# Will this change to a Trainium2 kernel pass its check?

The kernel runs 3 model parts in a row (unet, mamba780, pythia1b) on the 8 cores of one Trainium2 chip. It is written with Tile and Bass and kept as a source tree under src/, which a build step joins into one file. The check builds it, runs it in the instruction-level simulator with the race detector on, and compares the outputs with a reference. The source before the change passes.

## The change

~~~diff
--- a/src/mamba/prep.py
+++ b/src/mamba/prep.py
@@ -1,7 +1,8 @@
 from concourse import mybir
-from src.common.norm import rsqrt
+from src.common.norm import rsqrt_act
+from src.common.tables import LOGS, preload
 from src.common.warm import busy
-from src.mamba.config import CH, EPS, OWN, POS
+from src.mamba.config import CH, OWN, POS
 from src.mamba.plan import G_A
 ALU = mybir.AluOpType
 ACT = mybir.ActivationFunctionType
@@ -11,6 +12,7 @@
     nc, a = k.nc, k.arena
     T, A, V = nc.tensor, nc.scalar, nc.vector
     y0, h, ss, rs, junk, col, res, ident = [a[f"y0.{i}"] for i in range(3)], *(a["ma." + n] for n in ("h", "ss", "rs", "junk", "col", "res")), a["ident"]
+    preload(k, LOGS)
     def squares(i):
         s.act.chain(A)
         s.act.up(A.activation(out=junk[:, 0:CUT], in_=y0[i][:, 0:CUT], func=ACT.Square, accum_out=ss[:, i, 0:1]))
@@ -50,26 +52,27 @@
     s.act.hold(V, squared)
     s.dve.chain(V)
     s.dve.up(V.tensor_reduce(out=rs[:, :], in_=ss[:, :, :], axis=mybir.AxisListType.X, op=ALU.add))
-    s.dve.hold(nc.gpsimd)
-    rsqrt(k, s, rs[:, :], rs[:, :], EPS, 1.0 / CH)
-    s.pool.owns(rs)
+    s.dve.hold(A)
+    rsqrt_act(k, s, rs[:, :], rs[:, :], 1.0 / CH)
+    s.act.owns(rs)
     keep(2)
     keep(3)
-    s.pe.hold(V, kept)
-    tail = a.half(RES)[:, 0:320].rearrange("p (c t) -> p c t", t=32)
-    s.dve.up(V.tensor_copy(out=res[:, 0:10, :], in_=tail[:, :, 8:32]))
-    s.dve.up(V.tensor_copy(out=res[:, 10:12, :], in_=tail[:, 0:2, 8:32]))
+    def residual():
+        s.pe.hold(V, kept)
+        tail = a.half(RES)[:, 0:320].rearrange("p (c t) -> p c t", t=32)
+        s.dve.up(V.tensor_copy(out=res[:, 0:10, :], in_=tail[:, :, 8:32]))
+        s.dve.up(V.tensor_copy(out=res[:, 10:12, :], in_=tail[:, 0:2, 8:32]))
     s.dve.owns(res, junk, ss)
     for c in (s.pe, s.act, s.dve):
         c.owns(*y0)
     s.pe.owns(ident)
     s.act.owns(col, junk, ss)
     s.dve.owns(col)
-    return [ready[c] for c in range(OWN)]
+    return [ready[c] for c in range(OWN)], residual
 def scale(k, s):
     nc, a = k.nc, k.arena
     V, T, dg, rs = nc.vector, nc.tensor, a["ma.dg"], a["ma.rs"]
-    s.pool.hold(V)
+    s.act.hold(V)
     for i in range(3):
         n = s.dve.up(V.tensor_scalar(out=dg[:, i, :], in0=a["eye"][:, :], scalar1=rs[:, i : i + 1], scalar2=None, op0=ALU.mult))
     s.dve.hold(T, n)
--- a/src/mamba/project.py
+++ b/src/mamba/project.py
@@ -70,7 +70,7 @@
             for head in (2 * m, 2 * m + 1):
                 decay.spread(k, s, head, ready, spent)
         gated, faded, zs, turned = {}, {}, [], {}
-        tiles = prep.run(k, s)
+        tiles, residual = prep.run(k, s)
         preload(k, SOFTPLUS)
         matmuls(wu, 128 * PUT, tiles)
         projected = decay.project(k, s)
@@ -82,6 +82,7 @@
         keep()
         scale(x[:, 0, :])
         ready = split()
+        residual()
         convolve(PUT, True)
         scale(x[:, 1, :])
         matmuls(wu, 0)
~~~

## Review

The diff moves the rsqrt of prep.run from Pool to the scalar engine and delays two copies into res. The first look opens src/mamba/prep.py, the file with the first hunks: what surrounds the rsqrt, the reads of a.half(RES) and the holds in scale?

~~~text
$ cat -n src/mamba/prep.py | sed -n '1,80p'
1	from concourse import mybir
2	from src.common.norm import rsqrt
3	from src.common.warm import busy
4	from src.mamba.config import CH, EPS, OWN, POS
5	from src.mamba.plan import G_A
6	ALU = mybir.AluOpType
7	ACT = mybir.ActivationFunctionType
8	RES, SCALE = 5, 6
9	CUT = 768
10	def run(k, s):
11	    nc, a = k.nc, k.arena
12	    T, A, V = nc.tensor, nc.scalar, nc.vector
13	    y0, h, ss, rs, junk, col, res, ident = [a[f"y0.{i}"] for i in range(3)], *(a["ma." + n] for n in ("h", "ss", "rs", "junk", "col", "res")), a["ident"]
14	    def squares(i):
15	        s.act.chain(A)
16	        s.act.up(A.activation(out=junk[:, 0:CUT], in_=y0[i][:, 0:CUT], func=ACT.Square, accum_out=ss[:, i, 0:1]))
17	        s.act.chain(A)
18	        s.act.up(A.activation(out=junk[:, 0:256], in_=y0[i][:, 0:256], func=ACT.Square, accum_out=ss[:, i, 1:2]))
19	        x = y0[i][:, CUT:1280]
20	        s.dve.chain(V)
21	        s.dve.up(V.scalar_tensor_tensor(out=junk[:, CUT:1280], in0=x, scalar=1.0, in1=x, op0=ALU.mult, op1=ALU.mult, accum_out=ss[:, i, 2:3]))
22	    for i in range(3):
23	        for c in range(10):
24	            at = 384 * (c % 2) + 128 * i
25	            ins = T.transpose(out=a.half(c // 2)[:, at : at + 128], in_=y0[i][:, 128 * c : 128 * c + 128], identity=ident[:, :])
26	        turned = s.pe.up(ins)
27	        if i < 2:
28	            busy(k, s, 3)
29	            squares(i)
30	    for c in range(10):
31	        ins = T.transpose(out=a.half(RES)[:, 32 * c : 32 * c + 32], in_=y0[2][96:128, 128 * c : 128 * c + 128], identity=ident[96:128, 96:128])
32	    kept, ready = s.pe.up(ins), {}
33	    busy(k, s, 2)
34	    squares(2)
35	    s.pe.hold(A, turned)
36	    s.pe.hold(V, turned)
37	    def keep(b):
38	        if b == 0:
39	            ready[0] = ready[1] = s.dve, s.dve.up(V.tensor_copy(out=h[:, 0:2, :], in_=a.half(0)[:, 0 : 2 * POS].rearrange("p (c t) -> p c t", t=POS)))
40	        for c in (2 * b, 2 * b + 1) if b else ():
41	            src, gain = a.half(b)[:, 384 * (c % 2) : 384 * (c % 2) + POS], col[:, G_A + c : G_A + c + 1]
42	            if b < 4:
43	                ready[c] = s.dve, s.dve.up(V.tensor_scalar(out=h[:, c, :], in0=src, scalar1=gain, scalar2=None, op0=ALU.mult))
44	            else:
45	                ready[c] = s.act, s.act.up(A.activation(out=h[:, c, :], in_=src, func=ACT.Copy, scale=gain))
46	    squared = s.act.n
47	    keep(4)
48	    keep(0)
49	    keep(1)
50	    s.act.hold(V, squared)
51	    s.dve.chain(V)
52	    s.dve.up(V.tensor_reduce(out=rs[:, :], in_=ss[:, :, :], axis=mybir.AxisListType.X, op=ALU.add))
53	    s.dve.hold(nc.gpsimd)
54	    rsqrt(k, s, rs[:, :], rs[:, :], EPS, 1.0 / CH)
55	    s.pool.owns(rs)
56	    keep(2)
57	    keep(3)
58	    s.pe.hold(V, kept)
59	    tail = a.half(RES)[:, 0:320].rearrange("p (c t) -> p c t", t=32)
60	    s.dve.up(V.tensor_copy(out=res[:, 0:10, :], in_=tail[:, :, 8:32]))
61	    s.dve.up(V.tensor_copy(out=res[:, 10:12, :], in_=tail[:, 0:2, 8:32]))
62	    s.dve.owns(res, junk, ss)
63	    for c in (s.pe, s.act, s.dve):
64	        c.owns(*y0)
65	    s.pe.owns(ident)
66	    s.act.owns(col, junk, ss)
67	    s.dve.owns(col)
68	    return [ready[c] for c in range(OWN)]
69	def scale(k, s):
70	    nc, a = k.nc, k.arena
71	    V, T, dg, rs = nc.vector, nc.tensor, a["ma.dg"], a["ma.rs"]
72	    s.pool.hold(V)
73	    for i in range(3):
74	        n = s.dve.up(V.tensor_scalar(out=dg[:, i, :], in0=a["eye"][:, :], scalar1=rs[:, i : i + 1], scalar2=None, op0=ALU.mult))
75	    s.dve.hold(T, n)
76	    for i in range(3):
77	        ins = T.matmul(a.bank[SCALE][:, 128 * i : 128 * i + 128], lhsT=a["ones32"][:, :], rhs=dg[:, i, :], start=True, stop=True)
78	    n = s.pe.up(ins)
79	    def evacuate():
80	        s.pe.hold(V, n)
~~~

prep.run fills a.half(5) on the tensor engine, copies it to res on vector and then calls s.dve.owns(res, junk, ss); scale waits on s.pool. Hazards now open: overwrite of half 5 before the late copies, ownership of res recorded before its write, s.act counting, and EPS dropped. From the project.py hunks: what runs between prep.run and residual()?

~~~text
$ cat -n src/mamba/project.py | sed -n '1,80p'
1	from concourse import mybir
2	from src.common.pe import group
3	from src.common.tables import EXP, SILU, SOFTPLUS, preload
4	from src.mamba import decay, mix, plan, prep
5	from src.mamba.config import GET, OWN, POS, PUT, TAPS, VAL
6	ALU = mybir.AluOpType
7	ACT = mybir.ActivationFunctionType
8	PROJ, FIRST = (0, 1), 7
9	SLOT = {PUT: 1, GET: 2, 0: 0}
10	def run(k):
11	    nc, a = k.nc, k.arena
12	    T, A, V, col = nc.tensor, nc.scalar, nc.vector, a["ma.col"]
13	    h, wu, wz, R, x, acc, uc, sg, link, fade, diag, up = (a["ma." + n] for n in ("h", "wu", "wz", "R", "x", "acc", "uc", "sg", "link", "fade", "diag", "up"))
14	    with k.sections.open("ma.project") as s:
15	        banks, freed, mixed, soft, spent = [], [], {}, {}, []
16	        def matmuls(w, at, tiles=None):
17	            n = len(banks)
18	            bank = a.bank[PROJ[n % 2] if n else FIRST]
19	            if n >= 2:
20	                s.dve.hold(T, freed[n - 2])
21	            for c in range(OWN):
22	                if tiles:
23	                    line, count = tiles[c]
24	                    line.hold(T, count)
25	                ins = T.matmul(bank[:, 0:POS], lhsT=w[:, c, at : at + 128], rhs=h[:, c, :], start=c == 0, stop=c == OWN - 1)
26	            banks.append((bank[:, 0:POS], s.pe.up(ins)))
27	        def scale(out):
28	            bank, n = banks[len(freed)]
29	            s.pe.hold(V, n)
30	            freed.append(s.dve.up(V.tensor_tensor(out=out, in0=bank, in1=R[:, :], op=ALU.mult)))
31	        def convolve(m, scaled=False):
32	            u, out, tap = x[:, len(mixed) % 2, :], acc[:, SLOT[m], :], lambda j: col[:, plan.tap(m, j) : plan.tap(m, j) + 1]
33	            if not scaled:
34	                s.dve.hold(V, list(mixed.values())[-2])
35	                scale(u)
36	            s.dve.hold(V, freed[len(mixed)])
37	            s.dve.up(V.tensor_scalar(out=out, in0=u, scalar1=tap(3), scalar2=None, op0=ALU.mult))
38	            for back in (1, 2, 3):
39	                s.dve.chain(V)
40	                mixed[m] = s.dve.up(V.scalar_tensor_tensor(out=out[:, back:], in0=u[:, 0 : POS - back], scalar=tap(3 - back), in1=out[:, back:], op0=ALU.mult, op1=ALU.add))
41	        def convolve_pe(m, bank):
42	            s.dve.hold(T, freed[2 + m])
43	            at = TAPS * (m - 1)
44	            turned[m] = bank[:, 0:POS], s.pe.up(group(T, bank[:, 0:POS], ((diag[:, at + j, :], up[:, m - 1, j : j + POS]) for j in range(TAPS))))
45	        def soften(m):
46	            if m in turned:
47	                src, n = turned[m]
48	                s.pe.hold(A, n)
49	            else:
50	                src = acc[:, SLOT[m], :]
51	                s.dve.hold(A, mixed[m])
52	            soft[m] = s.act.up(A.activation(out=uc[:, m, :], in_=src, func=ACT.Silu))
53	        def gates(m):
54	            s.dve.hold(A, zs[m])
55	            gated[m] = s.act.up(A.activation(out=sg[:, m, :], in_=sg[:, m, :], func=ACT.Silu))
56	        def links():
57	            s.act.hold(T, soft[GET])
58	            b0, b1 = a.bank[4], a.bank[5]
59	            s.act.hold(T, spent[-1])
60	            for i, out in enumerate((b0[:, 0:POS], b1[:, 0:256], b1[:, 256:384])):
61	                ins = T.matmul(out, lhsT=uc[:, PUT, 128 * i : 128 * i + 128], rhs=uc[:, GET, 128 * i : POS], start=True, stop=True)
62	            s.pe.hold(A, s.pe.up(ins))
63	            s.act.up(A.copy(out=link[:, 0:384], in_=b0[:, 0:384]))
64	            s.act.up(A.copy(out=link[:, 384:768], in_=b1[:, 0:384]))
65	            return s.act.n
66	        def fades(m):
67	            for head in (2 * m, 2 * m + 1):
68	                faded[head] = s.dve.up(V.tensor_tensor(out=fade[:, head, :], in0=fade[:, head, :], in1=link[:, :], op=ALU.mult))
69	        def spread(m):
70	            for head in (2 * m, 2 * m + 1):
71	                decay.spread(k, s, head, ready, spent)
72	        gated, faded, zs, turned = {}, {}, [], {}
73	        tiles = prep.run(k, s)
74	        preload(k, SOFTPLUS)
75	        matmuls(wu, 128 * PUT, tiles)
76	        projected = decay.project(k, s)
77	        keep = prep.scale(k, s)
78	        ready = decay.steps(k, s, projected)
79	        preload(k, EXP)
80	        split = decay.turn(k, s, decay.sums(k, s, ready))
~~~

The first look showed that scale defines evacuate, whose body was cut off at line 80. This look, following those printed lines, asks what evacuate and the rest of src/mamba/prep.py do with bank 6 and the vector engine.

~~~text
$ cat -n src/mamba/prep.py | sed -n '79,110p'
79	    def evacuate():
80	        s.pe.hold(V, n)
81	        s.dve.up(V.tensor_copy(out=a["ma.R"][:, :], in_=a.bank[SCALE][:, 0:POS]))
82	        s.dve.chain(V)
83	    return evacuate
84	def wrap(k):
85	    with k.sections.open("ma.wrap") as s:
86	        for i in range(3):
87	            y0 = k.arena[f"y0.{i}"]
88	            s.pool.up(k.nc.gpsimd.tensor_copy(out=y0[:, 1280:1536], in_=y0[:, 0:256]))
89	            s.pool.owns(y0)
~~~

project.py line 74 to 80 shows preload, matmuls, decay.project, scale, decay.steps, preload, decay.sums and decay.turn after prep.run. evacuate writes ma.R from bank 6 at line 81. Which banks do the decay functions imported at line 4 write?

~~~text
$ cat -n src/mamba/decay.py | sed -n '1,80p'
1	from concourse import mybir
2	from src.common.pe import group
3	from src.common.pe import turn as turn_tiles
4	from src.mamba.config import OWN, POS, SEG
5	ALU = mybir.AluOpType
6	ACT = mybir.ActivationFunctionType
7	DT, COL, ROW = 2, 3, 2
8	PAIRS = ((4, 5), (6, 7))
9	def project(k, s):
10	    a, T = k.arena, k.nc.tensor
11	    for i in range(3):
12	        ins = group(T, a.bank[DT][:, 6 * i : 6 * i + 6], ((a["ma.h"][:, c, 128 * i : 128 * i + 128], a["ma.wdt"][:, c, :]) for c in range(OWN)))
13	    return s.pe.up(ins)
14	def steps(k, s, projected):
15	    nc, a = k.nc, k.arena
16	    V, dt, dta = nc.vector, a["ma.dt"], a["ma.dta"]
17	    bank, flat = a.bank[DT], dt[:, :, :].rearrange("p i h -> p (i h)")
18	    s.pe.hold(V, projected)
19	    for i in range(3):
20	        s.dve.up(V.scalar_tensor_tensor(out=dt[:, i, :], in0=bank[:, 6 * i : 6 * i + 6], scalar=a["ma.rs"][:, i : i + 1], in1=a["ma.per"][:, 12:18], op0=ALU.mult, op1=ALU.add))
21	    s.dve.hold(nc.scalar)
22	    s.act.hold(V, s.act.up(nc.scalar.activation(out=flat, in_=flat, func=ACT.Softplus)))
23	    rate, d3 = a["ma.na"][:, :].unsqueeze(1).to_broadcast([128, 3, 6]), a["ma.d3"]
24	    s.dve.up(V.tensor_tensor(out=dta[:, :, :], in0=dt[:, :, :], in1=rate, op=ALU.mult))
25	    s.dve.chain(V)
26	    for term in range(3):
27	        ready = s.dve.up(V.tensor_copy(out=d3[:, :, 6 * term : 6 * term + 6], in_=dta[:, :, :]))
28	        s.dve.chain(V)
29	        if term < 2:
30	            s.dve.up(V.tensor_tensor(out=dta[:, :, :], in0=dta[:, :, :], in1=d3[:, :, 6 * term : 6 * term + 6], op=ALU.subtract))
31	            s.dve.chain(V)
32	    return ready
33	def sums(k, s, ready):
34	    nc, a = k.nc, k.arena
35	    T, V, d3, upto, nrun, col = nc.tensor, nc.vector, a["ma.d3"], a["upto"], a["ma.nrun"], a.bank[COL]
36	    s.dve.hold(T, ready)
37	    for i in range(3):
38	        terms = ((upto if r == i else a["ones"], d3[:, r, 6 * term : 6 * term + 6]) for r in range(i + 1) for term in range(3))
39	        ins = group(T, col[:, 6 * i : 6 * i + 6], ((lhs[:, :], rhs) for lhs, rhs in terms))
40	    s.pe.hold(V, s.pe.up(ins))
41	    return s.dve.up(V.tensor_scalar_mul(nrun[:, :, :].rearrange("p i h -> p (i h)"), col[:, 0:18], -1.0))
42	def turn(k, s, ready):
43	    nc, a = k.nc, k.arena
44	    T, V, R3, row = nc.tensor, nc.vector, a["ma.R3"], a.bank[ROW]
45	    s.dve.hold(T, ready)
46	    n = s.pe.up(turn_tiles(T, row, (a["ma.nrun"][:, i, :] for i in range(3)), a["eye"][:, :]))
47	    rest, lo, minus = a["ma.run"], a["ma.lo"], row[0:6, 0:POS]
48	    def split():
49	        s.pe.hold(V, n)
50	        s.dve.up(V.tensor_scalar_mul(R3[0:6, :], minus, -1.0))
51	        s.dve.chain(V)
52	        s.dve.up(V.scalar_tensor_tensor(out=rest[:, :], in0=minus, scalar=-1.0, in1=R3[0:6, :], op0=ALU.mult, op1=ALU.subtract))
53	        s.dve.chain(V)
54	        s.dve.up(V.tensor_copy(out=lo[:, :], in_=rest[:, :]))
55	        s.dve.chain(V)
56	        s.dve.up(V.tensor_copy(out=R3[32:38, :], in_=lo[:, :]))
57	        return s.dve.up(V.tensor_tensor(out=R3[64:70, :], in0=rest[:, :], in1=lo[:, :], op=ALU.subtract))
58	    return split
59	def spread(k, s, h, ready, spent):
60	    nc, a = k.nc, k.arena
61	    T, A, R3, sel = nc.tensor, nc.scalar, a["ma.R3"], a["sel"]
62	    s.dve.hold(T, ready)
63	    if h >= 2:
64	        s.act.hold(T, spent[h - 2])
65	    banks = [a.bank[b] for b in PAIRS[h % 2]]
66	    marks = []
67	    for i in range(3):
68	        n, out = POS - 128 * i, banks[0][:, 0:POS] if i == 0 else banks[1][:, 256 * (i - 1) : 256 * (i - 1) + POS - 128 * i]
69	        T.matmul(out, lhsT=sel[:, h, :], rhs=R3[:, 128 * i : POS], start=True, stop=False)
70	        ins = T.matmul(out[:, 0:128], lhsT=a["ident"][:, :], rhs=a["mask"][:, :], start=False, stop=True)
71	        if i != 1:
72	            marks.append(s.pe.up(ins))
73	    for i in range(3):
74	        s.pe.hold(A, marks[min(i, 1)])
75	        src = banks[0][:, 0:POS] if i == 0 else banks[1][:, 256 * (i - 1) : 256 * (i - 1) + POS - 128 * i]
76	        n = s.act.up(A.activation(out=a["ma.fade"][:, h, SEG[i] : SEG[i + 1]], in_=src, func=ACT.Exp, bias=a["ma.nrun"][:, i, h : h + 1], scale=1.0))
77	    spent.append(n)
~~~

decay.py shows banks 2 and 3 for the sums and turn, and PAIRS gives banks 4 and 5 to even heads. spread waits on tensor for ready, the count returned by split at line 57. From project.py line 80: does spread of head 0 come after residual with any wait beyond split?

~~~text
$ cat -n src/mamba/project.py | sed -n '80,135p'
80	        split = decay.turn(k, s, decay.sums(k, s, ready))
81	        matmuls(wu, 128 * GET)
82	        keep()
83	        scale(x[:, 0, :])
84	        ready = split()
85	        convolve(PUT, True)
86	        scale(x[:, 1, :])
87	        matmuls(wu, 0)
88	        spread(0)
89	        convolve(GET, True)
90	        matmuls(wu, 128)
91	        spread(1)
92	        convolve(0)
93	        matmuls(wu, 256)
94	        s.pe.done(wu)
95	        spread(2)
96	        scale(up[:, 0, 3 : 3 + POS])
97	        scale(up[:, 1, 3 : 3 + POS])
98	        preload(k, SILU)
99	        soften(PUT)
100	        soften(GET)
101	        matmuls(wz, 0)
102	        matmuls(wz, 128)
103	        linked = links()
104	        convolve_pe(1, a.bank[3])
105	        soften(0)
106	        soften(1)
107	        s.act.hold(T, linked)
108	        convolve_pe(2, a.bank[5])
109	        scale(sg[:, 0, :])
110	        zs.append(freed[-1])
111	        s.act.hold(V, linked)
112	        mix.turn(k, s, 0, soft, faded, fades)
113	        soften(2)
114	        scale(sg[:, 1, :])
115	        zs.append(freed[-1])
116	        mix.turn(k, s, 1, soft, faded, fades)
117	        matmuls(wz, 256)
118	        s.pe.done(wz, h)
119	        mix.heads(k, s, 0, faded)
120	        mix.turn(k, s, 2, soft, faded, fades)
121	        mix.heads(k, s, 1, faded)
122	        scale(sg[:, 2, :])
123	        zs.append(freed[-1])
124	        for m in range(VAL):
125	            gates(m)
126	        mix.heads(k, s, 2, faded)
127	        for m in range(VAL):
128	            mix.gate(k, s, m, gated)
129	        s.dve.owns(up)
130	        s.pe.owns(diag, up, a["ma.wdt"], a["ones"], a["ones32"], a["upto"], a["eye"], a["sel"], a["mask"], a["ident"])
131	        s.act.owns(col)
132	        s.dve.owns(a["ma.na"], a["ma.per"], a["ma.rs"], a["ma.skip"], a["eye"], R, x, link, col)
133	        s.act.owns(link)
134	        s.all_own(acc, uc, sg, fade, *(a["ma." + n] for n in ("dt", "dta", "d3", "dg", "nrun", "R3", "run", "lo", "vd", "y", "y2", "yg")), *a.bank)
~~~

Yes in order, no in waits: spread(0) at line 88 waits through decay.py line 62 for ready from split at line 84, which the diff places before residual(). Whether its bank 5 is the memory of a.half(5) remains open. From the names half, up, hold, owns and chain printed so far: where are they defined?

~~~text
$ grep -rnE 'def (half|up|hold|owns|chain|rsqrt|rsqrt_act|preload|all_own|busy|open|done)\b|LOGS|(self|k|a)\.bank\b *=|halves|\bma\.(res|rs)\b' src
src/mamba/tail.py:5:from src.common.tables import LOGS, preload
src/mamba/tail.py:32:    T, V, pays, tot, xp, res = nc.tensor, nc.vector, a["ma.pays"], a["ma.tot"], a["xp"], a["ma.res"]
src/mamba/tail.py:35:        preload(k, LOGS)
src/mamba/decay.py:20:        s.dve.up(V.scalar_tensor_tensor(out=dt[:, i, :], in0=bank[:, 6 * i : 6 * i + 6], scalar=a["ma.rs"][:, i : i + 1], in1=a["ma.per"][:, 12:18], op0=ALU.mult, op1=ALU.add))
src/mamba/project.py:132:        s.dve.owns(a["ma.na"], a["ma.per"], a["ma.rs"], a["ma.skip"], a["eye"], R, x, link, col)
src/mamba/plan.py:22:        ("ma.ss", [128, 3, 3], F32), ("ma.rs", [128, 3], F32), ("ma.dt", [128, 3, 6], F32), ("ma.dta", [128, 3, 6], F32), ("ma.d3", [128, 3, 18], BF16), ("ma.nrun", [128, 3, 6], F32),
src/mamba/plan.py:23:        ("ma.res", [128, 12, 24], BF16), ("ma.mid", [128, 12, 24], F32), ("ma.tot", [128, 27], F32), ("xp", [128, 16, 24], BF16),
src/mamba/prep.py:71:    V, T, dg, rs = nc.vector, nc.tensor, a["ma.dg"], a["ma.rs"]
src/pythia/norm.py:4:from src.common.tables import LOGS, preload
src/pythia/norm.py:17:        preload(k, LOGS)
src/pythia/attend.py:4:from src.common.tables import GELU, LOGS, preload
src/pythia/attend.py:15:        preload(k, LOGS)
src/pythia/load.py:22:def up(k, ins):
src/common/norm.py:4:def rsqrt(k, s, out, src, eps, scale=None):
src/common/norm.py:13:def rsqrt_act(k, s, out, src, scale):
src/common/warm.py:4:def busy(k, s, count, bank=7):
src/common/arena.py:31:        self.bank = [nc.alloc_psum_tensor(f"bank{i}", [128, 512], F32) for i in range(BANKS)]
src/common/arena.py:42:    def half(self, i):
src/common/tables.py:1:SILU, EXP, LOGS = "silu_and_others", "exp_and_others", "natural_log_exp_and_others"
src/common/tables.py:3:def preload(k, name):
src/common/order.py:9:    def up(self, ins, by=1):
src/common/order.py:13:    def hold(self, engine, n=None):
src/common/order.py:17:    def owns(self, *tensors):
src/common/order.py:19:    def done(self, *tensors):
src/common/order.py:21:    def chain(self, engine):
src/common/order.py:29:    def all_own(self, *tensors):
src/common/order.py:38:    def open(self, name):
src/unet/norm.py:3:from src.common.tables import LOGS, preload
src/unet/norm.py:113:        preload(k, LOGS)
src/unet/conv.py:1:from src.common.tables import LOGS, SILU, preload
src/unet/conv.py:11:        preload(k, LOGS)
~~~

The definitions lie in src/common/order.py, arena.py, norm.py, tables.py and warm.py, with another up in src/pythia/load.py; bank i is a PSUM tensor of [128, 512] float32 at arena.py line 31. This look follows order.py: does hold wait for exactly the count given, and what does owns record?

~~~text
$ cat -n src/common/order.py | sed -n '1,70p'
1	from contextlib import contextmanager
2	SETS = 6
3	LINES = ("pe", "act", "dve", "pool", "aux")
4	def views(tensors):
5	    return [t[:] for t in {t.name: t for t in tensors}.values()]
6	class Count:
7	    def __init__(self, tc, name):
8	        self.sem, self.n, self.tensors, self.early = tc.alloc_semaphore(name), 0, [], {}
9	    def up(self, ins, by=1):
10	        ins.then_inc(self.sem, by)
11	        self.n += by
12	        return self.n
13	    def hold(self, engine, n=None):
14	        n = self.n if n is None else n
15	        if n > 0:
16	            engine.wait_ge(self.sem, n)
17	    def owns(self, *tensors):
18	        self.tensors += tensors
19	    def done(self, *tensors):
20	        self.early.setdefault(self.n, []).extend(tensors)
21	    def chain(self, engine):
22	        self.hold(engine)
23	class Section:
24	    def __init__(self, counts):
25	        for c in counts:
26	            c.n, c.tensors, c.early = 0, [], {}
27	        self.pe, self.act, self.dve, self.pool, self.aux = counts
28	        self.rows, self.values, self.sums = [], [], []
29	    def all_own(self, *tensors):
30	        for c in (self.pe, self.act, self.dve, self.pool, self.aux):
31	            if c.n:
32	                c.owns(*tensors)
33	class Sections:
34	    def __init__(self, tc):
35	        self.tc, self.turn = tc, 0
36	        self.sets = [[Count(tc, f"{line}{i}") for line in LINES] for i in range(SETS)]
37	    @contextmanager
38	    def open(self, name):
39	        counts = self.sets[self.turn % SETS]
40	        self.turn += 1
41	        done, s, nc = {}, Section(counts), self.tc.nc
42	        with self.tc.tile_critical(name=name, done=done):
43	            yield s
44	            for c, engine in zip(counts, (nc.tensor, nc.scalar, nc.vector, nc.gpsimd)):
45	                if c.n in c.early and c.tensors:
46	                    c.hold(engine)
47	                    c.up(engine.nop())
48	            for c in counts:
49	                for n, tensors in sorted({**c.early, **({c.n: c.early.get(c.n, []) + c.tensors} if c.n else {})}.items()):
50	                    done[(c.sem, n)] = views(tensors)
~~~

The grep in src placed half at line 42 of src/common/arena.py and the banks at line 31. This look asks whether half(5) is a view of bank 5.

~~~text
$ cat -n src/common/arena.py | sed -n '1,60p'
1	from concourse import mybir
2	BF16 = mybir.dt.bfloat16
3	F32 = mybir.dt.float32
4	SIZE = {BF16: 2, F32: 4}
5	ZONES = {}
6	_cursor = 0
7	for _name, _bytes in (
8	    ("const", 6656),
9	    ("vec", 4608),
10	    ("keep", 12544),
11	    ("w1", 33792),
12	    ("w2", 9376),
13	    ("w3", 32768),
14	    ("kv", 24576),
15	    ("u", 88448),
16	):
17	    ZONES[_name] = (_cursor, _bytes)
18	    _cursor += _bytes
19	TOTAL = _cursor
20	BANKS = 8
21	def bytes_of(shape, dtype):
22	    n = SIZE[dtype]
23	    for d in shape[1:]:
24	        n *= d
25	    return (n + 31) // 32 * 32
26	class Arena:
27	    def __init__(self, nc):
28	        self.nc, self.t = nc, {}
29	        nc.alloc_sbuf_tensor("arena", [128, TOTAL], mybir.dt.uint8)
30	        self.base = nc.sbuf_base - TOTAL
31	        self.bank = [nc.alloc_psum_tensor(f"bank{i}", [128, 512], F32) for i in range(BANKS)]
32	    def pack(self, zone, start, *rows):
33	        first, room = ZONES[zone]
34	        for name, shape, dtype in rows:
35	            assert name not in self.t, name
36	            self.t[name] = self.nc.alloc_sbuf_tensor_at(name.replace(".", "_"), list(shape), dtype, offset=self.base + first + start)
37	            start += bytes_of(shape, dtype)
38	            assert start <= room, f"{name} ends at {start} of {room} bytes in zone {zone}"
39	        return start
40	    def __getitem__(self, name):
41	        return self.t[name]
42	    def half(self, i):
43	        return self.bank[i][:, :].bitcast(BF16)
~~~

The grep in src placed rsqrt at line 4 and rsqrt_act at line 13 of src/common/norm.py. This look asks which constant replaces EPS, which waits rsqrt_act contains, and whether its last count is on s.act, on which scale now holds.

~~~text
$ cat -n src/common/norm.py | sed -n '1,40p'
1	from concourse import mybir
2	ALU = mybir.AluOpType
3	ACT = mybir.ActivationFunctionType
4	def rsqrt(k, s, out, src, eps, scale=None):
5	    P = k.nc.gpsimd
6	    n, w = out.shape[0], out.free_size()
7	    first, op = (0.0, ALU.max) if scale is None else (scale, ALU.mult)
8	    s.pool.up(P.tensor_scalar(out=out, in0=src, scalar1=first, scalar2=eps, op0=op, op1=ALU.add))
9	    s.pool.chain(P)
10	    power = k.arena["power"]
11	    s.pool.owns(power)
12	    return s.pool.up(P.tensor_tensor(out=out, in0=out, in1=power[0:n, 0:w], op=ALU.pow))
13	def rsqrt_act(k, s, out, src, scale):
14	    A, eps = k.nc.scalar, k.arena["eps5"]
15	    s.act.up(A.activation(out=out, in_=src, func=ACT.Ln, bias=eps[0 : out.shape[0], :], scale=scale))
16	    s.act.chain(A)
17	    s.act.owns(eps)
18	    return s.act.up(A.activation(out=out, in_=out, func=ACT.Exp, scale=-0.5))
~~~

half(5) bitcasts bank 5, so the overlap exists. hold waits for the stated count, owns only appends tensors with no count, and rsqrt_act ends with an increment of s.act. From the name race detector, in docs: does it judge two accesses by semaphore order or by simulated time, and where is it described?

~~~text
$ grep -rnE '[Rr]ace.?(detect|cond|check)|happens.before|vector.clock|detect_race' docs
(library or docs, not printed)
~~~

norm.py line 14 reads a tile eps5, and prep.py formerly passed EPS. From those two names: what value does eps5 receive and what is EPS, so that the replaced constant leaves the norm unchanged?

~~~text
$ grep -rnE 'eps5|\bEPS\b.*=' src
src/mamba/config.py:10:EPS = 1e-5
src/pythia/config.py:6:EPS = 1e-5
src/common/norm.py:14:    A, eps = k.nc.scalar, k.arena["eps5"]
src/common/consts.py:11:    ("eps5", [128, 1], F32),
src/common/consts.py:32:        up(pool.memset(a["eps5"][:, :], 1e-5))
src/common/consts.py:40:        s.pool.owns(ident, ones, gmix, a["power"], a["eps5"], a["blank"])
src/unet/norm.py:55:        dve.up(V.tensor_scalar(out=var[:, :], in0=var[:, :], scalar1=0.0, scalar2=EPS, op0=ALU.max, op1=ALU.add))
src/unet/config.py:8:EPS = 1e-6
~~~

EPS is 1e-5 and eps5 is filled with 1e-5 at consts.py line 32, so the constant is equal. The docs grep pointed to 02-psum.md lines 189 and 206, on two engines in one bank. This look asks whether that judgment rests on ordering by semaphores and covers a tensor write against a vector read.

~~~text
$ cat -n docs/trainium-docs/memories/02-psum.md | sed -n '178,215p'
(library or docs, not printed)
~~~

The page states that the detector enforces semaphore order by bank and quadrant between two engines, whatever the bytes; TensorE write against VectorE read is a listed pair. half(5) is bank 5, and the wait for split's count ends before the two moved copies. Does the detector report spread(0) against those copies?

## Verdict

1. The change runs the rsqrt on scalar and moves the two vector copies from a.half(5) to res from prep.run to after split().
2. arena.py:42-43 makes half(5) a view of bank 5. spread(0) takes banks 4 and 5 for head 0 (decay.py:8, 65) and writes columns 0 to 255 of bank 5 for i = 1, bytes 0 to 1023. The copies read bf16 columns 8 to 31 of each group of 32 up to column 319, all within bytes 16 to 639.
3. Before, the copies preceded split on vector, so the wait of tensor at decay.py:62 for the count of decay.py:57 covered them.
4. Now ready is taken at project.py:84 and residual() follows. hold waits for exactly that count (order.py:13-16). matmuls(wu, 0) waits for freed[0], which is earlier still; spent is empty and h is 0, so decay.py:63 adds nothing. Nothing orders the copies before the overwrite of bank 5. This hazard likely fires and weighs most.
5. The rsqrt closes: vector's count holds scalar, rsqrt_act chains Ln to Exp and increments s.act, scale holds vector on it. eps5 and EPS are both 1e-5 (consts.py:32, config.py:10).
6. Ownership closes: owns stores no count (order.py:17-18), and the final count is published at lines 48-50, after residual.
7. No wait for a later count was added in those lines, so a deadlock is unlikely. The placement of res and the body of preload were not read and stay open, with less weight.

Forecast: data race.

## The check

~~~text
tile_stack_unet_mamba780_pythia1b.py: 45 modules, 1952 lines
E   concourse.bass_interp.WorkerRaceCondition: Worker process crashed during simulation: 1 (exit code 1), 2 (exit code 1), 3 (exit code 1), 4 (exit code 1), 5 (exit code 1), 6 (exit code 1), 7 (exit code 1), 8 (exit code 1)
E   Worker 1 raised bass_rust.PsumBankConflict: PSUM bank conflict (core 0): PE WRITE(bank5) and the earlier DVE READ(bank5) both use PSUM bank 5, partitions 0-31, and nothing orders them: the earlier instruction is DVE instruction #223 and engine PE is only synchronized with DVE instructions through #221. Two engines may not access one 2048-byte PSUM bank within the same 32-partition quadrant at the same time, reads included and whether or not their bytes overlap (here partitions 0-127 on DVE and 0-127 on PE): the bank is one single-ported RAM per partition and the hardware does not arbitrate. On trn2 the NEFF runs to completion and NRT reports TRAINIUM_NC_ERROR_TYPE_PSUM_COLLISION (NRT_EXEC_COMPLETED_WITH_ERR, code 1004), a colliding read can return corrupted data and a colliding Activation or DVE write is mostly dropped; measured for every pairing of a PE write, an Activation read or write and a DVE read or write in one block, clean across quadrants and across banks. Order the two with a semaphore wait, or put them on different banks. (neuron-cc's scheduler fences such pairs, in a
E   Prior Instruction I-2174 : DVE TensorCopy out=[dt.bfloat16@timed_kernel/ma_res_240_set+240:[[288, 128], [1, 48]]] in=[dt.bfloat16@bank5_set+8:[[1024, 128], [32, 2], [1, 24]]]  update:S[dve0]++1 layer=timed_kernel
E   Current Instruction I-2199 :  PE Matmult out=[dt.float32@bank5_set:[[512, 128], [1, 256]]] in=[dt.bfloat16@timed_kernel/ma_R3_230_set+128:[[384, 96], [1, 256]], dt.bfloat16@timed_kernel/sel_116_set:[[768, 96], [1, 128]]] start_tensor_calc=True stop_tensor_calc=False tile_size=(128, 128) tile_position=(0, 0)  layer=timed_kernel
E   Prior READ AP: PhysicalAccessPattern(ap=[[1024, 128], [32, 2], [1, 24]], offset=8, dtype=dt.bfloat16, dynamic_ap_info=None, memref='bank5', memsetref='bank5_set', shape_register=None, bass_ap=None)
E   Current WRITE AP: PhysicalAccessPattern(ap=[[512, 128], [1, 256]], offset=0, dtype=dt.float32, dynamic_ap_info=None, memref='bank5', memsetref='bank5_set', shape_register=None, bass_ap=None)
E   Prior Instruction Traceback:
E     File "test_sim_stack_unet_mamba780_pythia1b.py", line 1161, in test_tile_stack_unet_mamba780_pythia1b
E       _rtest()
E     File "test_sim_stack_unet_mamba780_pythia1b.py", line 867, in test_tile_stack_unet_mamba780_pythia1b
E       _ret = tile_stack_unet_mamba780_pythia1b_kernel(tc, ins, outs)
E     File "src/main.py:16, in tile_stack_unet_mamba780_pythia1b_kernel
E       schedule__run(tc, ins, outs)
E     File "src/schedule.py:69, in schedule__run
E       mamba_layer__body(k)
E     File "src/mamba/layer.py:9, in mamba_layer__body
E       mamba_project__run(k)
E     File "src/mamba/project.py:85, in mamba_project__run
E       residual()
E     File "src/mamba/prep.py:64, in residual
E       s.dve.up(V.tensor_copy(out=res[:, 10:12, :], in_=tail[:, 0:2, 8:32]))
E   Current Instruction Traceback:
E     File "test_sim_stack_unet_mamba780_pythia1b.py", line 1161, in test_tile_stack_unet_mamba780_pythia1b
E       _rtest()
E     File "test_sim_stack_unet_mamba780_pythia1b.py", line 867, in test_tile_stack_unet_mamba780_pythia1b
E       _ret = tile_stack_unet_mamba780_pythia1b_kernel(tc, ins, outs)
E     File "src/main.py:16, in tile_stack_unet_mamba780_pythia1b_kernel
E       schedule__run(tc, ins, outs)
E     File "src/schedule.py:69, in schedule__run
E       mamba_layer__body(k)
E     File "src/mamba/layer.py:9, in mamba_layer__body
E       mamba_project__run(k)
E     File "src/mamba/project.py:89, in mamba_project__run
E       spread(0)
E     File "src/mamba/project.py:71, in spread
E       mamba_decay__spread(k, s, head, ready, spent)
E     File "src/mamba/decay.py:69, in mamba_decay__spread
E       T.matmul(out, lhsT=sel[:, h, :], rhs=R3[:, 128 * i : mamba_config__POS], start=True, stop=False)
E   (The other workers' errors are in this exception's `raised`, and on stderr.)
1 failed
~~~

## Finding the cause

The check answered yes: PsumBankConflict on bank 5 between the second moved copy, prep.py line 64, and the matmul at decay.py line 69 in spread(0); PE is synchronized with DVE through #221, the copy is #223. Does the kernel pass once spread waits for the count of that copy?

PsumBankConflict names the tensor write of bank 5 at decay.py line 69, called from spread(0) at project.py line 89, and the vector read of bank 5 by the last copy of residual, prep.py line 64. The wait at decay.py line 62 takes ready, which is the count returned by split() at decay.py line 57. The change put residual() at project.py line 85, after that count was taken, so both copies of the tail lie beyond what tensor waits for. Formerly they stood in prep.run, ahead of split on vector, and the same wait covered them. The patch lets residual return the count of its last copy and makes that count ready; it also covers split, which vector finishes first.

~~~diff
--- a/src/mamba/prep.py
+++ b/src/mamba/prep.py
@@ -61,7 +61,7 @@
         s.pe.hold(V, kept)
         tail = a.half(RES)[:, 0:320].rearrange("p (c t) -> p c t", t=32)
         s.dve.up(V.tensor_copy(out=res[:, 0:10, :], in_=tail[:, :, 8:32]))
-        s.dve.up(V.tensor_copy(out=res[:, 10:12, :], in_=tail[:, 0:2, 8:32]))
+        return s.dve.up(V.tensor_copy(out=res[:, 10:12, :], in_=tail[:, 0:2, 8:32]))
     s.dve.owns(res, junk, ss)
     for c in (s.pe, s.act, s.dve):
         c.owns(*y0)
--- a/src/mamba/project.py
+++ b/src/mamba/project.py
@@ -81,8 +81,8 @@
         matmuls(wu, 128 * GET)
         keep()
         scale(x[:, 0, :])
-        ready = split()
-        residual()
+        split()
+        ready = residual()
         convolve(PUT, True)
         scale(x[:, 1, :])
         matmuls(wu, 0)
~~~

The conflict on bank 5 should be gone, because tensor then waits for both copies before spread(0). The kernel likely passes, with outputs equal to the reference within tolerance; the placement of res was not read and is the remaining doubt.

~~~text
tile_stack_unet_mamba780_pythia1b.py: 45 modules, 1952 lines
Relative error of output 0 in the simulator: 3.822e-03
Relative error of output 1 in the simulator: 5.809e-03
Relative error of output 2 in the simulator: 6.598e-03
1 passed
~~~

The fix was run again with one part left out at a time (lines of the changed kernel):
- src/mamba/prep.py:64: not needed, the check passes without it.
- src/mamba/project.py:84: needed, the last part left.

What is left of the fix, which passes:

~~~diff
--- a/src/mamba/project.py
+++ b/src/mamba/project.py
@@ -81,8 +81,8 @@
         matmuls(wu, 128 * GET)
         keep()
         scale(x[:, 0, :])
-        ready = split()
-        residual()
+        split()
+        ready = residual()
         convolve(PUT, True)
         scale(x[:, 1, :])
         matmuls(wu, 0)
~~~

## Why

The change places residual() after ready = split() in src/mamba/project.py. Its two vector copies read a.half(5), which arena.py makes a view of bank 5, while spread(0) writes bank 5 from tensor after waiting, at decay.py line 62, for split's count. The first run reported PsumBankConflict: PE was synchronized with DVE through #221, and the copy was #223. The try, with ready taken from residual(), passed. It also passed without the return in prep.py: ready is then None, and hold in order.py takes the vector count current at the call, which includes both copies and the later convolve(PUT).

In these runs, the conflict appeared when spread(0) waited for a vector count taken before the copies out of bank 5; in the original source and the versions that passed, that count included them.

Read before the verdict: src/mamba/prep.py:1-80, src/mamba/project.py:1-80, src/mamba/prep.py:79-110, src/mamba/decay.py:1-80, src/mamba/project.py:80-135, src/common/order.py:1-70, src/common/arena.py:1-60, src/common/norm.py:1-40, docs/trainium-docs/memories/02-psum.md:178-215.
